# Will this change to a Trainium2 kernel pass its check?

The kernel runs 3 model parts in a row (loftr, wavlm, wan) on the 8 cores of one Trainium2 chip. It is written with Tile and Bass and kept as a source tree under src/, which a build step joins into one file. The check builds it, runs it in the instruction-level simulator with the race detector on, and compares the outputs with a reference. The source before the change passes.

## The change

~~~diff
--- a/src/common/direct.py
+++ b/src/common/direct.py
@@ -8,14 +8,19 @@
 def arrivals(arm, rank, targets):
     return sum(bin(engines(arm, s, rank)).count("1") for s in range(8) if rank in targets(s))
 def send_all(tc, cc, parcels, targets, acquire):
-    (got,) = cc.sems
+    got, sent = cc.sems
     for arm in tc.SwitchCoreId([mybir.EngineType.Pool], n=NODE):
         rank = arm.logical % 8
+        count = 0
         for to in targets(rank):
             pa = PhysicalAddress.from_phys(physical(arm, to), node_id=0)
+            mask = engines(arm, rank, to)
             for dst, src in parcels(rank):
-                cc.remote_dma(dst, src, remote_sem=got, pid=pa.pnc, routing_id=pa.rid, dma_engine_mask=engines(arm, rank, to))
-        if not targets(rank):
+                cc.remote_dma(dst, src, remote_sem=got, local_sem=sent, pid=pa.pnc, routing_id=pa.rid, dma_engine_mask=mask)
+                count += bin(mask).count("1")
+        if count:
+            cc.wait_inc(sent, count, acquire_for_writing=[src for _, src in parcels(rank)], block_collective=True)
+        else:
             cc.wait_entry_barrier(synchronizes=acquire)
         total = arrivals(arm, rank, targets) * len(parcels(rank))
         if total:
--- a/src/common/exchange.py
+++ b/src/common/exchange.py
@@ -11,9 +11,15 @@
             if self.last is not None:
                 stack.enter_context(tc.issue_after(self.last))
             outs = [dst for dst, _ in pairs]
-            cc = stack.enter_context(tc.collective(replica_groups=ALL, shared_outs=outs, sems=len(pairs), stream=stream))
-            incs = [cc.remote_dma_broadcast_einops(dst, src, remote_sem=got, **how) for got, (dst, src) in zip(cc.sems, pairs)]
-            for got, inc, (dst, _) in zip(cc.sems, incs, pairs):
+            cc = stack.enter_context(tc.collective(replica_groups=ALL, shared_outs=outs, sems=len(pairs) + 1, stream=stream))
+            *slots, sent = cc.sems
+            incs = [
+                cc.remote_dma_broadcast_einops(dst, src, remote_sem=got, local_sem=sent, **how)
+                for got, (dst, src) in zip(slots, pairs)
+            ]
+            own = tc.nc.gpsimd.remote_dma_broadcast_local_sem_inc * len(pairs)
+            cc.wait_inc(sent, own, acquire_for_writing=[src for _, src in pairs], block_collective=True)
+            for got, inc, (dst, _) in zip(slots, incs, pairs):
                 cc.wait_inc(got, inc, acquire=[dst])
             self.last = cc.last_trigger.ins
     def gather(self, *pairs, pattern=GATHER, stream=None):
@@ -26,7 +32,7 @@
             if self.last is not None:
                 stack.enter_context(tc.issue_after(self.last))
             cc = stack.enter_context(tc.collective(
-                replica_groups=ALL, shared_outs=outs, sems=1, stream=stream, alternate_barrier_sems=True))
+                replica_groups=ALL, shared_outs=outs, sems=2, stream=stream, alternate_barrier_sems=True))
             send_all(tc, cc, parcels, targets, outs)
     def quiet_gather(self, dst, src, pattern, after):
         pool = self.tc.nc.gpsimd
--- a/src/schedule.py
+++ b/src/schedule.py
@@ -56,7 +56,6 @@
     loftr.feed_forward(h, k, l)
     with s.block(h, "stream_wavlm_o"):
         wavlm_loads.loads(s, w, ins, ("o",))
-        wan_loads.slot_columns(h, s, n, ins)
     wavlm.project(h, s, k, w, l["l_y"], l["l_y"][:, :, 0:NA])
     window(x, w)
     loftr.rows_out(h, k, l)
@@ -68,6 +67,7 @@
         wan_loads.mod_columns(s, n, ins, 0)
         wan_loads.mod_columns(s, n, ins, 1)
         wavlm_loads.ffn_loads(s, w, ins)
+        wan_loads.slot_columns(h, s, n, ins)
     x.gather(*((flat(w[f"w_xg{c}"]), flat3(w[f"w_nb{c}"])) for c in range(2)))
     wan.cond(h, k, n)
     wan.modulation(h, k, n)
~~~

## Review

The change adds a local semaphore to remote sends in direct.py and exchange.py and moves slot_columns in schedule.py. This grep in lib/concourse is to find out where wait_inc and remote_dma_broadcast_einops of a collective are defined.

~~~text
$ grep -rnE 'def (wait_inc|remote_dma|remote_dma_broadcast_einops|wait_entry_barrier|collective|last_trigger|remote_dma_broadcast|trigger|_auto_trigger)\b|remote_dma_broadcast_local_sem_inc' lib/concourse
(library or docs, not printed)
~~~

The grep pointed to lib/concourse/tile.py lines 647, 727, 952 and 1108 for the collective. This read of tile.py lines 600 to 679 is to find out the contract of the collective.

~~~text
$ cat -n lib/concourse/tile.py | sed -n '600,679p'
(library or docs, not printed)
~~~

The earlier grep pointed to tile.py line 727 for wait_inc of the collective. This read of tile.py lines 727 to 806 is to find out what acquire_for_writing and block_collective do.

~~~text
$ cat -n lib/concourse/tile.py | sed -n '727,806p'
(library or docs, not printed)
~~~

Separate from the library reads, the change also moves slot_columns in schedule.py. This grep over src is to find out where slot_columns and mod_columns stand, and which tiles, blocks and exchanges surround them.

~~~text
$ grep -rnE 'slot_columns|mod_columns|x\.(gather|scatter|direct|quiet_gather)|Exchange\(|\.block\(' src
src/wan/loads.py:29:def mod_columns(s, t, ins, part):
src/wan/loads.py:33:def slot_columns(h, s, t, ins):
src/wavlm/exchange.py:11:    x.direct([kg[:, :, :, :], vn[:, :, :]], parcels, targets, "window")
src/schedule.py:26:    x = Exchange(tc)
src/schedule.py:36:    with s.block(h, "stream_loftr", small=[s.late]):
src/schedule.py:41:    x.scatter((l["l_got"][:, :], l["l_send"][:, :]), pattern=ROWS)
src/schedule.py:42:    with s.block(h, "stream_loftr_o", gate=l["l_got"]):
src/schedule.py:46:    x.scatter((l["l_pab"][:, :], l["l_pre"][:, :]), pattern=ROWS)
src/schedule.py:49:    with s.block(h, "stream_wavlm", gate=l["l_pab"], small=[s.late, s.bias]):
src/schedule.py:57:    with s.block(h, "stream_wavlm_o"):
src/schedule.py:59:        wan_loads.slot_columns(h, s, n, ins)
src/schedule.py:66:    with s.block(h, "stream_mod", gate=w["w_vn"], small=[s.late]):
src/schedule.py:68:        wan_loads.mod_columns(s, n, ins, 0)
src/schedule.py:69:        wan_loads.mod_columns(s, n, ins, 1)
src/schedule.py:71:    x.gather(*((flat(w[f"w_xg{c}"]), flat3(w[f"w_nb{c}"])) for c in range(2)))
src/schedule.py:74:    x.gather((n["n_modg"][:, :].rearrange("p (r c) -> p r c", r=8), n["n_msend"][:, :]), stream="mod")
src/schedule.py:75:    x.quiet_gather(y0_all[:, :, :], l["l_ynat"][:, :], "R p f -> S R p f", w["w_xg1"][:, :, :, :])
src/schedule.py:76:    with s.block(h, "stream_cq0", gate=w["w_xg1"]):
src/schedule.py:79:    x.scatter(*((flat(w[f"w_parts{c}"]), flat(w[f"w_part{c}"])) for c in range(2)))
src/schedule.py:84:    with s.block(h, "stream_cq2", gate=w["w_parts1"]):
src/schedule.py:88:    x.gather((flat(n["n_ng"]), flat3(n["n_wn"])))
src/schedule.py:89:    x.quiet_gather(
src/schedule.py:94:    with s.block(h, "stream_cq3", gate=n["n_ng"]):
src/schedule.py:98:    x.gather((n["n_sg"][:, :], n["n_srow"][:, :]), pattern="R p f -> S (R p) f")
src/schedule.py:101:    with s.block(h, "stream_co", gate=n["n_sg"]):
src/schedule.py:105:    x.scatter((flat(n["n_recv"]), flat(n["n_send"])))
src/schedule.py:111:    with s.block(h, "stream_last", gate=n["n_recv"]):
src/schedule.py:114:    with s.block(h, "stream_ffn"):
src/schedule.py:116:    x.gather(*((flat(n[f"n_hg{c}"]), flat3(n[f"n_h3{c}"])) for c in range(4)))
src/schedule.py:117:    x.quiet_gather(y1_all[:, :, :], w["w_ynat"][:, :], "R p f -> S R p f", n["n_hg3"][:, :, :, :])
src/schedule.py:126:    x.scatter(*((flat(n[f"n_parts{c}"]), flat(n[f"n_part{c}"])) for c in range(4)))
src/schedule.py:128:    x.gather((n["n_yall"][:, :, :], n["n_ynat"][:, :]))
~~~

The tile.py lines showed that everything sent on a local_sem slot needs an executed wait before the next descriptor reset, and before a signal by which another core may write over a source. Open hazards: slot ring reuse across streams, source release, Pool blocking, and the moved slot_columns. This read of src/schedule.py is to find out which tiles and readers lie between the two places.

~~~text
$ cat -n src/schedule.py | sed -n '18,97p'
18	    return t[:, :, :, :].rearrange(pattern)
19	def flat3(t):
20	    return t[:, :, :].rearrange("p a b -> p (a b)")
21	def run(tc, ins, outs):
22	    nc = tc.nc
23	    arena = Arena(nc)
24	    h = Hands(tc)
25	    s = Stream(tc)
26	    x = Exchange(tc)
27	    s.small, s.rows, s.late, s.bias = (Lane(tc, None, n) for n in ("small", "rows", "late", "bias"))
28	    k = arena.plan(consts.ROWS)
29	    l, w, n = arena.plan(loftr_plan.ROWS), arena.plan(wavlm_plan.ROWS), arena.plan(wan_plan.ROWS)
30	    ins = {name: v[:] for name, v in ins.items()}
31	    ins["table"] = nc.inline_tensor(consts.table_data(), name="table_in")[:, :]
32	    ins["percore"] = nc.inline_tensor(consts.per_core_data().reshape(8 * 128, consts.PER_CORE), name="percore_in")[:, :]
33	    y0_all = nc.dram_tensor("y0_all", [8, 80, 768], BF16)
34	    y1_all = nc.dram_tensor("y1_all", [8, 64, 768], BF16)
35	    loftr.opening(h, s, k, l, ins)
36	    with s.block(h, "stream_loftr", small=[s.late]):
37	        wan_loads.mem_rows(s, n, ins)
38	        wan_loads.cross_columns(s, n, ins)
39	        wan_loads.bias_rows(s.late, nc.sync, n, ins)
40	    wavlm.zeros(h, k, w)
41	    x.scatter((l["l_got"][:, :], l["l_send"][:, :]), pattern=ROWS)
42	    with s.block(h, "stream_loftr_o", gate=l["l_got"]):
43	        loftr_front.later_loads(s, l, ins, ("o", "mup"))
44	    loftr.queries(h, k, l)
45	    loftr.prefix(h, k, l)
46	    x.scatter((l["l_pab"][:, :], l["l_pre"][:, :]), pattern=ROWS)
47	    loftr.inside(h, k, l)
48	    wan.mem_columns(h, k, n)
49	    with s.block(h, "stream_wavlm", gate=l["l_pab"], small=[s.late, s.bias]):
50	        loftr_front.later_loads(s, l, ins, ("mdown",))
51	        wavlm_loads.bias_loads(s.bias, nc.sync, w, ins)
52	        wavlm_loads.loads(s, w, ins, ("k", "v", "q"))
53	        wavlm_loads.small_loads(h, s.late, nc.sync, k, w, ins)
54	        wan_loads.vector_rows(h, s.late, nc.sync, k["rows2"], ins)
55	    loftr.closing(h, k, l, n)
56	    loftr.feed_forward(h, k, l)
57	    with s.block(h, "stream_wavlm_o"):
58	        wavlm_loads.loads(s, w, ins, ("o",))
59	        wan_loads.slot_columns(h, s, n, ins)
60	    wavlm.project(h, s, k, w, l["l_y"], l["l_y"][:, :, 0:NA])
61	    window(x, w)
62	    loftr.rows_out(h, k, l)
63	    wan.keep_warm(h, k, 10)
64	    wavlm.vector_table(h, k, w)
65	    wavlm.attention(h, k, w, l["l_y"], l["l_y"][:, :, 0:NA])
66	    with s.block(h, "stream_mod", gate=w["w_vn"], small=[s.late]):
67	        wan_loads.late_small(h, s.late, nc.sync, n, ins)
68	        wan_loads.mod_columns(s, n, ins, 0)
69	        wan_loads.mod_columns(s, n, ins, 1)
70	        wavlm_loads.ffn_loads(s, w, ins)
71	    x.gather(*((flat(w[f"w_xg{c}"]), flat3(w[f"w_nb{c}"])) for c in range(2)))
72	    wan.cond(h, k, n)
73	    wan.modulation(h, k, n)
74	    x.gather((n["n_modg"][:, :].rearrange("p (r c) -> p r c", r=8), n["n_msend"][:, :]), stream="mod")
75	    x.quiet_gather(y0_all[:, :, :], l["l_ynat"][:, :], "R p f -> S R p f", w["w_xg1"][:, :, :, :])
76	    with s.block(h, "stream_cq0", gate=w["w_xg1"]):
77	        wan_loads.square(s, n, ins, "cq", range(0, 2))
78	    wavlm.feed_forward(h, k, w)
79	    x.scatter(*((flat(w[f"w_parts{c}"]), flat(w[f"w_part{c}"])) for c in range(2)))
80	    wan.rope_tables(h, k, n)
81	    wan.spread(h, k, n)
82	    wan.fold(h, n, range(0, 3))
83	    wan.keep_warm(h, k, 8)
84	    with s.block(h, "stream_cq2", gate=w["w_parts1"]):
85	        wan_loads.square(s, n, ins, "cq", range(2, 3))
86	    wavlm.finish(h, k, w)
87	    wan.input_norm(h, k, n, w)
88	    x.gather((flat(n["n_ng"]), flat3(n["n_wn"])))
89	    x.quiet_gather(
90	        n["n_kv2g"][:, :, :, :, :].rearrange("p t a r c -> p (t a) r c"), flat(n["n_kvs2"], "p t a c -> p (t a) c"),
91	        "R p j c -> S p j R c", n["n_ng"][:, :, :, :])
92	    wan.fold(h, n, range(3, 6))
93	    wan.keep_warm(h, k, 12)
94	    with s.block(h, "stream_cq3", gate=n["n_ng"]):
95	        wan_loads.square(s, n, ins, "cq", range(3, 4))
96	        wan_loads.square(s, n, ins, "o", range(0, 1))
97	    wan.queries_keys(h, k, n)
~~~

The grep over src pointed to src/wan/loads.py lines 29 and 33 for mod_columns and slot_columns. This read of that file is to find out which tiles slot_columns writes.

~~~text
$ cat -n src/wan/loads.py | sed -n '1,70p'
1	from concourse import bass
2	from src.common.stream import weight_view
3	from src.wan.config import B_MOD, B_SLOT, B_UP, COND, G_CK, G_CQ, G_SLOT
4	def slots(me):
5	    return (me // 2) * 3 + (me % 2) * 2, (me // 2) * 3 + 1
6	def vector_rows(h, lane, engine, rows, ins):
7	    lane.holds(rows)
8	    def up(dst, src):
9	        lane.up(engine.dma_start(out=dst, in_=src), 16)
10	    def lines(name):
11	        return ins["wan_" + name].rearrange("(n p) -> n p", p=128)
12	    up(rows[COND : COND + 12, :], ins["wan_cond"].rearrange("o (n p) -> (o n) p", p=128))
13	    up(rows[B_MOD : B_MOD + 9, :], lines("b_mod"))
14	    heads = slots(h.me(engine))
15	    for i, name in enumerate(("b_q", "b_k", "b_v")):
16	        for j in range(2):
17	            up(rows[B_SLOT + 2 * i + j : B_SLOT + 2 * i + j + 1, :], lines(name)[bass.ds(heads[j], 1), :])
18	    for i, name in enumerate(("g_qn", "g_kn")):
19	        for j in range(2):
20	            up(rows[G_SLOT + 2 * i + j : G_SLOT + 2 * i + j + 1, :], lines(name)[bass.ds(heads[j], 1), :])
21	    up(rows[G_CQ : G_CQ + 12, :], lines("g_cqn"))
22	    up(rows[G_CK : G_CK + 12, :], lines("g_ckn"))
23	    up(rows[B_UP : B_UP + 5, 0:112], ins["wan_b_up"].rearrange("(n p) -> n p", p=112))
24	def mem_rows(s, t, ins):
25	    s.halves(("n", "mem"), t["n_mem"], ins["wan_mem"], parts=1)
26	def cross_columns(s, t, ins):
27	    for i, name in enumerate(("w_ck", "w_cv")):
28	        s.load(t["n_wckv"][:, :, i * 192 : i * 192 + 192], weight_view(ins["wan_" + name]), t["n_wckv"])
29	def mod_columns(s, t, ins, part):
30	    src = weight_view(ins["wan_w_mod"])
31	    rows = slice(6 * part, 6 * part + 6)
32	    s.load(t["n_wmod"][:, rows, :], src[:, rows, :], t["n_wmod"])
33	def slot_columns(h, s, t, ins):
34	    me = h.me(h.nc.sync)
35	    first = (me // 2) * 3 + me % 2
36	    for i, name in enumerate(("w_q", "w_k", "w_v")):
37	        s.load(t["n_raw"][:, :, i, :], weight_view(ins["wan_" + name])[:, :, bass.ds(first * 128, 256)], t["n_raw"])
38	def square(s, t, ins, name, parts):
39	    src = weight_view(ins["wan_w_" + name])
40	    for q in parts:
41	        s.load(t[f"n_w{name}{q}"][:, :, :], src[:, 3 * q : 3 * q + 3, :], t[f"n_w{name}{q}"])
42	def feed_forward(s, t, ins):
43	    s.load(t["n_wup"][:, :, :], weight_view(ins["wan_w_up"]), t["n_wup"])
44	    s.load(t["n_wdown"][:, :, :], ins["wan_w_down"].rearrange("(k p) n -> p k n", p=112), t["n_wdown"])
45	def bias_rows(lane, engine, t, ins):
46	    for i, name in enumerate(("b_ck", "b_cv")):
47	        lane.up(engine.dma_start(out=t["n_bckv"][0:1, i * 192 : i * 192 + 192], in_=ins["wan_" + name].unsqueeze(0)), 16)
48	    lane.holds(t["n_bckv"])
49	def late_small(h, lane, engine, t, ins):
50	    for i, name in enumerate(("b_o", "b_cq", "b_co", "b_down")):
51	        lane.up(engine.dma_start(out=t["n_bias"][:, i, :], in_=ins["wan_" + name].rearrange("(n p) -> n p", p=128)), 16)
52	    half = h.me(engine) % 2
53	    for i, name in enumerate(("cos", "sin")):
54	        src = ins["wan_" + name].rearrange("(a p) d -> p a d", p=128)
55	        lane.up(engine.dma_start(out=t["n_csn"][:, i * 6 : i * 6 + 4, :], in_=src), 16)
56	        lane.up(engine.dma_start(out=t["n_csn"][:, i * 6 + 4 : i * 6 + 6, :], in_=src[:, bass.ds(half * 2, 2), :]), 16)
57	    lane.holds(t["n_bias"], t["n_csn"])
~~~

The read of loads.py showed slot_columns fills n_raw. This grep over src is to find out each line that names n_raw, n_wmod or the gate tile w_vn, with their places in the plans.

~~~text
$ grep -rnE 'n_raw|n_wmod|w_vn\b|w_wup|w_wo\b|n_wcq0' src
src/wan/plan.py:3:    ("n_wmod", [128, 12, 1152], BF16, "W1", 36864),
src/wan/plan.py:12:    ("n_raw", [128, 12, 3, 256], BF16, "W1", 0),
src/wan/mod.py:17:                bank[:, n : n + 1], lhsT=t["n_wmod"][:, kk, n * 128 : n * 128 + 128], rhs=t["n_sc"][:, kk : kk + 1],
src/wan/mod.py:36:                bank[:, i : i + 1], lhsT=t["n_raw"][:, kk, i // 2, (i % 2) * 128 : (i % 2) * 128 + 128],
src/wan/mod.py:59:            low = t["n_raw"][:, 6 + kk, :, bass.ds(at[0], 128)]
src/wan/mod.py:60:            top = t["n_raw"][:, kk, :, bass.ds(at[1], 128)]
src/wan/loads.py:32:    s.load(t["n_wmod"][:, rows, :], src[:, rows, :], t["n_wmod"])
src/wan/loads.py:37:        s.load(t["n_raw"][:, :, i, :], weight_view(ins["wan_" + name])[:, :, bass.ds(first * 128, 256)], t["n_raw"])
src/wavlm/layer.py:38:        have = ffn.up(h, x=x, w=t["w_wup"], bias=bias, hid=t["w_hid"], tiles=FF_TILES, rows=128, banks=h.bank)
src/wavlm/close.py:20:    done = pe.up(matmul.weight_cols(nc, bank, t["w_wo"], t["w_mixT"], range(KT), 6, N))
src/wavlm/plan.py:6:    ("w_wo", [128, 6, 768], BF16, "W2", 27648),
src/wavlm/plan.py:7:    ("w_wup", [128, 6, 384], BF16, "W2", 36864),
src/wavlm/plan.py:15:    ("w_vn", [128, 2, 768], BF16, "WF", 4608),
src/wavlm/exchange.py:2:    vn, kg = t["w_vn"], t["w_kg"]
src/wavlm/attend.py:23:                    bank[:, i * 128 : (i + 1) * 128], lhsT=t["w_vn"][:, rt, pair * 128 : (pair + 1) * 128],
src/schedule.py:66:    with s.block(h, "stream_mod", gate=w["w_vn"], small=[s.late]):
~~~

The change adds to the slots a collective takes, so reuse in the ring is open. This grep in lib/concourse is to find out how many collective slots the ring has.

~~~text
$ grep -rnE 'take_collective_slots|collective_slots|COLLECTIVE_S|num_collective|collective_sem|ring of collective' lib/concourse/tile.py
(library or docs, not printed)
~~~

The grep over src named src/wavlm/exchange.py line 11 as the caller of the direct collective. This read is to find out what targets and parcels are for each rank, which enter the count of sent in direct.py along with the engine masks.

~~~text
$ cat -n src/wavlm/exchange.py | sed -n '1,30p'
1	def window(x, t):
2	    vn, kg = t["w_vn"], t["w_kg"]
3	    def parcels(rank):
4	        i = rank % 4
5	        return [
6	            (kg[:, i, :, :].rearrange("p k n -> p (k n)"), t["w_ks"][:, :, :].rearrange("p k n -> p (k n)")),
7	            (vn[(i % 2) * 64 : (i % 2) * 64 + 64, i // 2, :], t["w_vs"][:, :]),
8	        ]
9	    def targets(rank):
10	        return range(rank // 4 * 4, rank // 4 * 4 + 4)
11	    x.direct([kg[:, :, :, :], vn[:, :, :]], parcels, targets, "window")
~~~

The earlier lines of mod.py 17, 36 and 59 read n_raw and n_wmod. This grep over src/wan is to find out which functions hold those lines and which of wan's functions call them, for the order against the moved loads.

~~~text
$ grep -rnE '^def |^    def |section\(|mod\.|qkv\.' src/wan
src/wan/tokens.py:7:def tiles(bank, n=N):
src/wan/tokens.py:9:def quarters(t, name):
src/wan/tokens.py:11:def gated(h, t, *, banks, done, gate, base, out):
src/wan/tokens.py:21:def halves(wait, counts):
src/wan/tokens.py:23:def output(h, k, t, y):
src/wan/tokens.py:28:    def mix(head):
src/wan/tokens.py:41:def queries(h, k, t, x2b):
src/wan/tokens.py:64:def cross(h, k, t, q):
src/wan/tokens.py:68:    def score(pair, out):
src/wan/tokens.py:94:def cross_output(h, k, t, cmix):
src/wan/tokens.py:107:def second_norm(h, k, t, x3b):
src/wan/layer.py:6:def _names(t, *ns):
src/wan/layer.py:8:def cond(h, k, t):
src/wan/layer.py:9:    with h.section("wan_cond"):
src/wan/layer.py:10:        mod.silu(h, k, t)
src/wan/layer.py:13:def modulation(h, k, t):
src/wan/layer.py:14:    with h.section("wan_mod"):
src/wan/layer.py:15:        mod.columns(h, k, t, h.bank[7])
src/wan/layer.py:18:def keep_warm(h, k, count, bank=7):
src/wan/layer.py:19:    with h.section("warm"):
src/wan/layer.py:22:def mem_columns(h, k, t):
src/wan/layer.py:23:    with h.section("wan_mem"):
src/wan/layer.py:28:def normal_keys(h, k, t):
src/wan/layer.py:29:    with h.section("wan_normal_keys"):
src/wan/layer.py:33:def turn_keys(h, k, t):
src/wan/layer.py:34:    with h.section("wan_turn_keys"):
src/wan/layer.py:39:def spread(h, k, t):
src/wan/layer.py:40:    with h.section("wan_spread"):
src/wan/layer.py:41:        mod.slot_bias(h, k, t, h.bank[5], mod.spread(h, t))
src/wan/layer.py:44:def fold(h, t, rows):
src/wan/layer.py:45:    with h.section("wan_fold"):
src/wan/layer.py:46:        mod.fold(h, t, rows)
src/wan/layer.py:49:def rope_tables(h, k, t):
src/wan/layer.py:50:    with h.section("wan_tables"):
src/wan/layer.py:55:def input_norm(h, k, t, w):
src/wan/layer.py:56:    with h.section("wan_input"):
src/wan/layer.py:61:def queries_keys(h, k, t):
src/wan/layer.py:62:    with h.section("wan_qk"):
src/wan/layer.py:63:        qkv.project(h, k, t)
src/wan/layer.py:67:def values_rope(h, k, t):
(89 lines in all)
~~~

The grep had pointed to tile.py line 2410, where slots are taken. Still open are the ready signal's waits. This read of lines 2400 to 2479 is to find out what the ready signal waits on among slots and outs.

~~~text
$ cat -n lib/concourse/tile.py | sed -n '2400,2479p'
(library or docs, not printed)
~~~

The grep over src/wan showed slot_bias called in spread and fold in fold, after the moved loads. This read of src/wan/mod.py is to find out whether lines 17, 36 and 59 stand in columns, slot_bias or fold.

~~~text
$ cat -n src/wan/mod.py | sed -n '1,70p'
1	from concourse import bass, mybir
2	from src.common.consts import HALF
3	from src.wan.config import B_MOD, B_SLOT, COND, SCALE1, SCALE2, SHIFT1
4	ALU, ACT = mybir.AluOpType, mybir.ActivationFunctionType
5	def silu(h, k, t):
6	    nc, act, dve = h.nc, h.act, h.dve
7	    cond = k["vecs2"][:, COND : COND + 12]
8	    half = act.up(nc.scalar.activation(t["n_mods"][:, 0:12], cond, ACT.Tanh, scale=0.5))
9	    dve.wait(act, half)
10	    dve.then(nc.vector.tensor_scalar(t["n_mods"][:, 12:24], t["n_mods"][:, 0:12], 0.5, 0.5, ALU.mult, ALU.add))
11	    return dve.up(nc.vector.tensor_tensor(t["n_sc"][:, :], t["n_mods"][:, 12:24], cond, ALU.mult))
12	def columns(h, k, t, bank):
13	    nc, pe, dve = h.nc, h.pe, h.dve
14	    for n in range(9):
15	        for kk in range(12):
16	            ins = nc.tensor.matmul(
17	                bank[:, n : n + 1], lhsT=t["n_wmod"][:, kk, n * 128 : n * 128 + 128], rhs=t["n_sc"][:, kk : kk + 1],
18	                start=kk == 0, stop=kk == 11,
19	            )
20	    dve.wait(pe, pe.up(ins))
21	    dve.up(nc.vector.tensor_tensor(t["n_msend"][:, :], bank[:, 0:9], k["vecs2"][:, B_MOD : B_MOD + 9], ALU.add))
22	def spread(h, t):
23	    nc, dve = h.nc, h.dve
24	    g, m = t["n_modg"], t["n_mods"]
25	    nc.vector.tensor_copy(m[:, :], g[:, :])
26	    dve.then(nc.vector.tensor_copy(t["n_mod0"][:, :], g[:, SHIFT1 : SHIFT1 + 12]))
27	    for at in (SCALE1, SCALE2):
28	        ins = nc.vector.tensor_scalar(m[:, at : at + 12], g[:, at : at + 12], 1.0, None, ALU.add)
29	    return dve.up(ins)
30	def slot_bias(h, k, t, bank, ready):
31	    nc, pe, dve = h.nc, h.pe, h.dve
32	    pe.wait(dve, ready)
33	    for i in range(6):
34	        for kk in range(12):
35	            ins = nc.tensor.matmul(
36	                bank[:, i : i + 1], lhsT=t["n_raw"][:, kk, i // 2, (i % 2) * 128 : (i % 2) * 128 + 128],
37	                rhs=t["n_mod0"][:, kk : kk + 1], start=kk == 0, stop=kk == 11,
38	            )
39	    dve.wait(pe, pe.up(ins))
40	    pair = bank[:, 0:6].rearrange("p (a e) -> p a e", e=2)
41	    out = t["n_bslot"][:, 0:6].rearrange("p (a e) -> p a e", e=2)
42	    tmp = t["n_btmp"][:, 0:6].rearrange("p (a e) -> p a e", e=2)
43	    mask = [k["percore"][:, HALF + i : HALF + i + 1] for i in range(2)]
44	    for slot in range(2):
45	        ins = nc.vector.tensor_scalar(tmp[:, :, slot], pair[:, :, 0], mask[slot], None, ALU.mult)
46	    dve.then(ins)
47	    for slot in range(2):
48	        ins = nc.vector.scalar_tensor_tensor(out[:, :, slot], pair[:, :, 1], mask[1 - slot], tmp[:, :, slot], ALU.mult, ALU.add)
49	    dve.then(ins)
50	    return dve.up(nc.vector.tensor_tensor(t["n_bslot"][:, 0:6], t["n_bslot"][:, 0:6], k["vecs2"][:, B_SLOT : B_SLOT + 6], ALU.add))
51	def fold(h, t, rows):
52	    nc, act, dve = h.nc, h.act, h.dve
53	    wf = t["n_wf"][:, :, :, :].rearrange("p k (a e) c -> p k a e c", e=2)
54	    halves = [h.me(e) % 2 for e in (nc.scalar, nc.vector)]
55	    done = []
56	    for kk in rows:
57	        for slot in range(2):
58	            at = [x * 128 if slot == 0 else (1 - x) * 128 for x in halves]
59	            low = t["n_raw"][:, 6 + kk, :, bass.ds(at[0], 128)]
60	            top = t["n_raw"][:, kk, :, bass.ds(at[1], 128)]
61	            tmp = t["n_junk32"][:, slot, :, :]
62	            if len(done) > 1:
63	                act.wait(dve, done[-2])
64	            have = act.up(nc.scalar.activation(tmp, low, ACT.Copy, scale=t["n_mods"][:, SCALE1 + 6 + kk : SCALE1 + 7 + kk]))
65	            dve.wait(act, have)
66	            done.append(dve.up(nc.vector.scalar_tensor_tensor(
67	                wf[:, kk, :, slot, :], top, t["n_mods"][:, SCALE1 + kk : SCALE1 + kk + 1], tmp, ALU.mult, ALU.add)))
~~~

mod.py shows that n_raw is read in slot_bias and fold, both behind the new load at schedule.py lines 81 and 82. Still open: the placement of later ready signals by the scheduler. This run is to answer whether the local counts and the moved loads leave the kernel sound.

## Verdict

1. The change gives each send a local_sem slot, adds an executed Pool wait on it, and moves slot_columns from schedule.py line 59 to after line 70.
2. Counts: tile.py lines 643 to 648 ask, for a point-to-point send, for as many as there are different engines across all its masks, and for a broadcast, the broadcast constant. The change sums the one bits of mask over the sends in direct.py and multiplies the constant by len(pairs) in exchange.py. wavlm/exchange.py lines 3 to 10 give each rank four targets and two parcels.
3. Sources: acquire_for_writing names them, so later writes by this core wait (tile.py lines 742 to 745).
4. Descriptor resets: in direct.py the wait executes in the arm that sends; tile.py lines 655 to 664 say SwitchCoreId itself adds no reset, while a tc.If that sends inside an arm does.
5. Slots: the default ring has 8 (tile.py line 1478), and four pairs take five. By tile.py lines 2422 to 2425 a ready signal waits out the counts declared before it, both on its own slots and on the ones held by its key's preceding collective, minus any that the latter had settled.
6. Blocking: each core waits on Pool for its own sends, which need the peers' ready signals. Those likely stand in the same order on all cores; the scheduler's placement was not read, so this is the weightiest open risk.
7. n_raw occupies W1 from 0; n_wmod starts at 36864. Readers, mod.py lines 36, 59 and 60, run at schedule.py lines 81 and later. Tile's order for overlaps in W1 was not read. The likely outcome is a pass.

Forecast: passes.

## The check

~~~text
tile_stack_loftr_wavlm_wan.py: 39 modules, 1977 lines
Relative error of output 0 in the simulator: 3.018e-03
Relative error of output 1 in the simulator: 8.437e-03
Relative error of output 2 in the simulator: 8.072e-03
1 passed
~~~

## What the pass rests on

The changed kernel passed with relative errors of 3.018e-03, 8.437e-03 and 8.072e-03. The release of the sources named in acquire_for_writing is the likely support. This read of src/wan/plan.py is to find out which tiles share bytes with the sources of sends.

~~~text
$ cat -n src/wan/plan.py | sed -n '1,60p'
1	from src.common.arena import BF16, F32
2	ROWS = [
3	    ("n_wmod", [128, 12, 1152], BF16, "W1", 36864),
4	    *((f"n_wo{q}", [128, 3, 1536], BF16, "W1", 9216 * q) for q in range(4)),
5	    *((f"n_wcq{q}", [128, 3, 1536], BF16, "W1", 36864 + 9216 * q) for q in range(4)),
6	    *((f"n_wco{q}", [128, 3, 1536], BF16, "W2", 9216 * q) for q in range(4)),
7	    ("n_wup", [128, 12, 560], BF16, "W1", 0),
8	    ("n_wdown", [112, 5, 1536], BF16, "W1", 13440),
9	    *((f"n_hg{c}", [128, 8, 3, 64], BF16, "W1", 36864 + 3072 * c) for c in range(4)),
10	    *((f"n_part{c}", [128, 8, 3, 64], BF16, "W1", 49152 + 3072 * c) for c in range(4)),
11	    *((f"n_parts{c}", [128, 8, 3, 64], BF16, "W1", 61440 + 3072 * c) for c in range(4)),
12	    ("n_raw", [128, 12, 3, 256], BF16, "W1", 0),
13	    ("n_wckv", [128, 12, 384], BF16, "WM", 18432),
14	    ("n_wf", [128, 6, 6, 128], BF16, "WF", 0),
15	    ("n_mem", [128, 2, 1536], BF16, "W2", 36864),
16	    ("n_memT", [128, 12, 256], BF16, "W2", 27648),
17	    ("n_junk", [128, 1536], BF16, "AC", 33472),
18	    ("n_junk32", [128, 2, 3, 128], F32, "W2", 30720),
19	    ("n_kvs2", [128, 2, 2, 192], BF16, "W1", 18432),
20	    ("n_kv2g", [128, 2, 2, 8, 192], BF16, "WM", 0),
21	    ("n_k2T", [128, 12, 256], BF16, "WM", 12288),
22	    ("n_modg", [128, 72], F32, "CK", 15456),
23	    ("n_mods", [128, 72], F32, "CK", 15744),
24	    ("n_sc", [128, 12], BF16, "CK", 16032),
25	    ("n_mod0", [128, 12], BF16, "CK", 16064),
26	    ("n_bslot", [128, 8], F32, "CK", 16096),
27	    ("n_btmp", [128, 6], F32, "CK", 16320),
28	    ("n_msend", [128, 9], F32, "CK", 16160),
29	    ("n_gg", [128, 12], F32, "CK", 16224),
30	    ("n_r2", [128, 2], F32, "CK", 16288),
31	    ("n_bias", [12, 4, 128], BF16, "CK", 7264),
32	    ("n_bckv", [1, 384], BF16, "CK", 5152),
33	    ("n_wn", [128, 6, 64], BF16, "AC", 29888),
34	    ("n_ng", [128, 8, 6, 64], BF16, "W2", 18432),
35	    ("n_csn", [128, 12, 64], BF16, "W1", 64512),
36	    ("n_dup", [128, 12, 128], BF16, "W2", 24576),
37	    ("n_cs", [128, 2, 768], BF16, "WM", 24576),
38	    ("n_kq", [128, 1792], BF16, "AC", 0),
39	    ("n_rot", [128, 1792], BF16, "AC", 3584),
40	    ("n_sqr", [128, 2, 512], BF16, "AC", 7168),
41	    ("n_t1", [128, 2, 512], BF16, "AC", 9216),
42	    ("n_t2", [128, 2, 512], BF16, "AC", 33472),
43	    ("n_rk", [128, 512], F32, "AC", 11264),
44	    ("n_p", [128, 3, 512], BF16, "AC", 13312),
45	    ("n_v", [128, 4, 256], BF16, "AC", 16384),
46	    ("n_pT", [128, 4, 768], BF16, "WM", 18432),
47	    ("n_srow", [1, 1024], BF16, "AC", 25280),
48	    ("n_sg", [8, 1024], BF16, "AC", 31424),
49	    ("n_neg", [128, 6], F32, "AC", 23296),
50	    ("n_tot", [128, 6], F32, "AC", 23328),
51	    ("n_rq", [128, 6], F32, "AC", 23360),
52	    ("n_send", [128, 8, 2, 64], BF16, "AC", 18432),
53	    ("n_recv", [128, 8, 2, 64], BF16, "AC", 20480),
54	    ("n_mixB", [128, 4, 64], BF16, "AC", 22784),
55	    ("n_x2", [128, 12, 64], F32, "W2", 36864),
56	    ("n_x2b", [128, 12, 64], BF16, "W2", 39936),
57	    ("n_x3", [128, 12, 64], F32, "W2", 41472),
58	    ("n_x3b", [128, 12, 64], BF16, "W2", 44544),
59	    ("n_q2p", [128, 6, 4, 64], BF16, "AC", 0),
60	    ("n_p2", [128, 6, 256], BF16, "AC", 3072),
~~~

This read of src/wavlm/plan.py is to find out the placement of the wavlm tiles, the sources of its sends among them.

~~~text
$ cat -n src/wavlm/plan.py | sed -n '1,45p'
1	from src.common.arena import BF16, F32
2	ROWS = [
3	    ("w_wk", [128, 6, 768], BF16, "W2", 0),
4	    ("w_wv", [128, 6, 768], BF16, "W2", 9216),
5	    ("w_wq", [128, 6, 768], BF16, "W2", 18432),
6	    ("w_wo", [128, 6, 768], BF16, "W2", 27648),
7	    ("w_wup", [128, 6, 384], BF16, "W2", 36864),
8	    ("w_wdown", [128, 3, 768], BF16, "W2", 41472),
9	    ("w_bias", [6, 5, 128], BF16, "CK", 10336),
10	    ("w_bv", [1, 768], BF16, "CK", 11616),
11	    ("w_mixT", [128, 6, 64], BF16, "CK", 13152),
12	    ("w_vs", [64, 768], BF16, "CK", 13920),
13	    ("w_pos", [128, 6, 256], BF16, "WF", 0),
14	    ("w_qbd", [128, 6, 2, 64], BF16, "WF", 3072),
15	    ("w_vn", [128, 2, 768], BF16, "WF", 4608),
16	    ("w_kg", [128, 4, 6, 64], BF16, "AC", 12288),
17	    ("w_ks", [128, 6, 64], BF16, "AC", 18432),
18	    ("w_neg", [128, 6], F32, "AC", 19200),
19	    ("w_sum", [128, 6], F32, "AC", 19232),
20	    ("w_x1", [128, 6, 64], F32, "AC", 19456),
21	    ("w_x1b", [128, 6, 64], BF16, "AC", 20992),
22	    ("w_rs", [128, 64], F32, "AC", 21760),
23	    ("w_sq", [128, 6, 64], BF16, "AC", 22016),
24	    ("w_p", [128, 6, 256], BF16, "AC", 25280),
25	    ("w_pT", [128, 12, 128], BF16, "AC", 28352),
26	    ("w_c", [128, 6, 64], F32, "AC", 31424),
27	    ("w_n", [128, 6, 64], F32, "AC", 32960),
28	    *((f"w_nb{c}", [128, 3, 64], BF16, "AC", 34496 + 384 * c) for c in range(2)),
29	    ("w_hid", [128, 3, 512], BF16, "AC", 35264),
30	    *((f"w_xg{c}", [128, 8, 3, 64], BF16, "W2", 3072 * c) for c in range(2)),
31	    *((f"w_part{c}", [128, 8, 3, 64], BF16, "W2", 6144 + 3072 * c) for c in range(2)),
32	    *((f"w_parts{c}", [128, 8, 3, 64], BF16, "W2", 12288 + 3072 * c) for c in range(2)),
33	    ("w_x2", [128, 6, 64], F32, "AC", 25280),
34	    ("w_x2b", [128, 6, 64], BF16, "AC", 26816),
35	    ("w_y", [128, 6, 64], BF16, "AC", 27584),
36	    ("w_ynat", [64, 768], BF16, "AC", 28352),
37	]
~~~

This read of src/loftr/plan.py is to find out where the sources of loftr's sends lie and which tiles over their bytes may be written after a send.

~~~text
$ cat -n src/loftr/plan.py | sed -n '1,50p'
1	from src.common.arena import BF16, F32
2	ROWS = [
3	    ("l_wk", [128, 6, 768], BF16, "W1", 0),
4	    ("l_wv", [128, 6, 768], BF16, "W1", 9216),
5	    ("l_wq", [128, 6, 768], BF16, "W1", 18432),
6	    ("l_wo", [128, 6, 768], BF16, "W1", 27648),
7	    ("l_wup", [128, 6, 1536], BF16, "W1", 36864),
8	    ("l_wdown", [128, 12, 768], BF16, "W1", 55296),
9	    ("l_bias", [12, 5, 128], BF16, "CK", 7264),
10	    ("l_bv", [1, 768], BF16, "CK", 8544),
11	    ("l_vrows", [128, 128], BF16, "CK", 10080),
12	    ("l_xrow", [80, 768], BF16, "AC", 1856),
13	    ("l_xT", [128, 6, 80], BF16, "AC", 3392),
14	    ("l_c", [128, 6, 80], F32, "AC", 4352),
15	    ("l_sq", [128, 6, 80], BF16, "AC", 6272),
16	    ("l_rs", [128, 80], F32, "AC", 7232),
17	    ("l_n", [128, 6, 80], BF16, "AC", 7552),
18	    ("l_h", [128, 6, 80], BF16, "AC", 8512),
19	    ("l_kT", [128, 6, 80], BF16, "AC", 9472),
20	    ("l_e1", [128, 480], F32, "AC", 10432),
21	    ("l_e2", [128, 480], F32, "AC", 12352),
22	    ("l_qa", [128, 12, 128], BF16, "WM", 0),
23	    ("l_qb", [128, 12, 128], BF16, "WM", 3072),
24	    ("l_v1", [80, 12, 65], BF16, "AC", 16192),
25	    ("l_knat", [80, 768], BF16, "AC", 17760),
26	    ("l_send", [128, 780], BF16, "AC", 19296),
27	    ("l_got", [128, 780], BF16, "AC", 26496),
28	    ("l_pre", [128, 780], BF16, "AC", 28064),
29	    ("l_pab", [128, 780], BF16, "AC", 29632),
30	    ("l_sm", [80, 12, 128], BF16, "WM", 6144),
31	    ("l_x1", [128, 6, 80], F32, "AC", 36864),
32	    ("l_mix", [80, 768], BF16, "AC", 10432),
33	    ("l_mixT", [128, 6, 80], BF16, "AC", 12352),
34	    ("l_x1b", [128, 6, 80], BF16, "AC", 17760),
35	    ("l_hid", [128, 12, 80], BF16, "AC", 20864),
36	    ("l_y", [128, 6, 80], BF16, "AC", 22784),
37	    ("l_ynat", [80, 768], BF16, "AC", 23744),
38	]
~~~

The three plans show sources sharing bytes with later tiles: n_kvs2 with n_wo2 at W1 18432, l_send with w_x1 in AC. The count of sent guards both release and slot reuse. This grep in lib/concourse/race_detector.pyi is to find out when the detector reports a semaphore race.

~~~text
$ grep -rnE 'SemaphoreRace|RaceCondition|class |def (on_|remote|wait|local)|ambig|[Mm]onotonic' lib/concourse/race_detector.pyi
(library or docs, not printed)
~~~

The earlier schedule lines stop at 97, so the loads over n_kvs2 after them were not seen. This read of schedule.py lines 94 to 135 is to find out which gates and collectives follow the quiet gathers of lines 75 and 89, and where the four-pair collectives stand.

~~~text
$ cat -n src/schedule.py | sed -n '94,135p'
94	    with s.block(h, "stream_cq3", gate=n["n_ng"]):
95	        wan_loads.square(s, n, ins, "cq", range(3, 4))
96	        wan_loads.square(s, n, ins, "o", range(0, 1))
97	    wan.queries_keys(h, k, n)
98	    x.gather((n["n_sg"][:, :], n["n_srow"][:, :]), pattern="R p f -> S (R p) f")
99	    wan.values_rope(h, k, n)
100	    wan.keep_warm(h, k, 6, bank=5)
101	    with s.block(h, "stream_co", gate=n["n_sg"]):
102	        wan_loads.square(s, n, ins, "o", range(1, 4))
103	        wan_loads.square(s, n, ins, "co", range(0, 1))
104	    wan.self_attention(h, k, n)
105	    x.scatter((flat(n["n_recv"]), flat(n["n_send"])))
106	    wan.normal_keys(h, k, n)
107	    wan.turn_keys(h, k, n)
108	    wan.keep_warm(h, k, 3)
109	    wan.zeros(h, n)
110	    wavlm.rows_out(h, k, w)
111	    with s.block(h, "stream_last", gate=n["n_recv"]):
112	        wan_loads.square(s, n, ins, "co", range(1, 4))
113	    wan.token_stages(h, k, n, w)
114	    with s.block(h, "stream_ffn"):
115	        wan_loads.feed_forward(s, n, ins)
116	    x.gather(*((flat(n[f"n_hg{c}"]), flat3(n[f"n_h3{c}"])) for c in range(4)))
117	    x.quiet_gather(y1_all[:, :, :], w["w_ynat"][:, :], "R p f -> S R p f", n["n_hg3"][:, :, :, :])
118	    y0 = outs[0]
119	    gate = nc.sync.keepalive_nop([nc.sync.lower_ap(n["n_hg3"][:, :, :, :])])
120	    with tc.issue_after(gate.ins):
121	        nc.sync.dma_start(out=y0[0:512, :].rearrange("(r p) f -> r p f", p=NA), in_=y0_all[:, 0:NA, :])
122	        nc.sync.dma_start(out=y0[512:640, :].rearrange("(r p) f -> r p f", p=NB), in_=y0_all[:, NA:, :])
123	        nc.sync.dma_start(out=outs[1][:, :].rearrange("(r p) f -> r p f", p=NA), in_=y1_all[:, :, :])
124	    wan.keep_warm(h, k, 10)
125	    wan.feed_forward(h, k, n)
126	    x.scatter(*((flat(n[f"n_parts{c}"]), flat(n[f"n_part{c}"])) for c in range(4)))
127	    wan.finish(h, k, n)
128	    x.gather((n["n_yall"][:, :, :], n["n_ynat"][:, :]))
129	    for half in range(2):
130	        dst = outs[2][:, half * 768 : half * 768 + 768].rearrange("(r p) f -> p r f", p=NA)
131	        (nc.sync, nc.scalar)[half].dma_start(out=dst, in_=n["n_yall"][half * 64 : half * 64 + 64, :, :])
~~~

The last read showed two collectives with four pairs, at lines 116 and 126; the two-pair ones stand at lines 71 and 79 of the earlier listing. The grep of the stubs named SemaphoreRace without its rule. This run is to answer whether the kernel still passes when the count of sent covers one pair only.

In _sends each broadcast of a collective adds the constant to the same slot sent, so the one wait on it counts len(pairs) broadcasts. The full count guards the sources against later writes, and it keeps the slot's expected value equal to its real value when the ring hands it out again. With the count of one pair, the gather of w_xg0 and w_xg1 has two sends of which either can meet the wait, and the surplus stays in the slot. The kernel should fail in the run with a semaphore race, or otherwise with a data race.

~~~diff
--- a/src/common/exchange.py
+++ b/src/common/exchange.py
@@ -17,7 +17,7 @@
                 cc.remote_dma_broadcast_einops(dst, src, remote_sem=got, local_sem=sent, **how)
                 for got, (dst, src) in zip(slots, pairs)
             ]
-            own = tc.nc.gpsimd.remote_dma_broadcast_local_sem_inc * len(pairs)
+            own = tc.nc.gpsimd.remote_dma_broadcast_local_sem_inc
             cc.wait_inc(sent, own, acquire_for_writing=[src for _, src in pairs], block_collective=True)
             for got, inc, (dst, _) in zip(slots, incs, pairs):
                 cc.wait_inc(got, inc, acquire=[dst])
~~~

The build likely succeeds, and the race detector then ends the run with SemaphoreRace on the slot sent of a collective with two or four pairs, since different increments can meet its wait.

~~~text
tile_stack_loftr_wavlm_wan.py: 39 modules, 1977 lines
E   concourse.bass_interp.WorkerRaceCondition: Worker process crashed during simulation: 1 (exit code 1), 2 (exit code 1), 3 (exit code 1), 4 (exit code 1), 5 (exit code 1), 6 (exit code 1), 7 (exit code 1), 8 (exit code 1)
E   Worker 1 raised bass_rust.SemaphoreRace: Pool (I-5703) waits for semaphore $122 collective_0_88 >= 32, which can be met by Pool (I-2675) (incremented it to 32) and also by Pool (I-2676) (incremented it to 48): on hardware the wait may pass after either.
E   (The other workers' errors are in this exception's `raised`, and on stderr.)
1 failed
~~~

## Why

In src/common/exchange.py, `_sends` lets all broadcasts of one collective raise the single slot `sent`, and the Pool wait on it counts the broadcast constant times `len(pairs)`. With that count the changed kernel passed. With only the factor removed, worker 1 raised SemaphoreRace: Pool's wait for `collective_0_88` >= 32 could be met by an increment to 32 and also by one to 48. The message names neither the collective of src/schedule.py nor the slot's role in it. The runs do not isolate `acquire_for_writing`, `block_collective`, the window count in src/common/direct.py or the moved load of `n_raw`.

In these runs, the kernel held where the waits in `_sends` counted the increments of every send on their slot, and failed where the wait on `sent` counted one send's for several.

Read before the verdict: lib/concourse/tile.py:600-679, lib/concourse/tile.py:727-806, src/schedule.py:18-97, src/wan/loads.py:1-70, src/wavlm/exchange.py:1-30, lib/concourse/tile.py:2400-2479, src/wan/mod.py:1-70.
